# Will this change to a Trainium2 kernel pass its check?

The kernel runs 3 model parts in a row (fnetl, yuan, dsdec) on the 8 cores of one Trainium2 chip. It is written with Tile and Bass and kept as a source tree under src/, which a build step joins into one file. The check builds it, runs it in the instruction-level simulator with the race detector on, and compares the outputs with a reference. The source before the change passes.

## The change

~~~diff
--- a/src/schedule.py
+++ b/src/schedule.py
@@ -96,9 +96,9 @@
         ex.wait(m)
         yfinish.add(nc, a, banks, m)
     yfinish.rows(nc, a, banks)
-    ex.send(2, y1.rearrange("r p t c -> r p (t c)"), a["y_rows"][:].rearrange("p t c -> p (t c)"), GATHER, "R p x -> S R p x")
-    ex.wait(2)
-    yfinish.store(tc, y1, outs[1])
+    to_first(tc, ex, 2, y1, lambda r: y1[r], a["y_rows"][:])
+    with tc.If(nc.sync.partition_id() == 0):
+        yfinish.store(tc, y1, outs[1])
 def last_tokens(tc, a, s, ex, pool, cached, mlp):
     nc = tc.nc
     bulk = attend.Bulk(nc, a, pool)
@@ -167,14 +167,13 @@
     output.gate_up(tc, a, pool, lambda: mlp.take(4), lambda: mlp.take(2))
     s.advance("d_gu")
     output.down(tc, a)
-    ex.send(3, a["d_pall"][:], a["d_part"][:], GATHER, "R p k t -> S p R k t")
+    to_first(tc, ex, 3, a["d_pall"][:], lambda r: a["d_pall"][:, r], a["d_part"][:])
     mlp.take(len(mlp.pieces) - 8)
     bulk_send(a, ex, 0)
     mlp.rest()
     s.advance("d_down")
     bulk_rows(tc, a, ex, y1, outs)
     s.advance("b_rows")
-    ex.wait(3)
     output.final(tc, a, outs[2])
 def load_order(s, ins):
     fplan.loads(s, ins)
@@ -225,6 +224,7 @@
             with tc.If(nc.sync.partition_id() == 0):
                 nc.sync.dma_start(out=outs[0][:, :], in_=y0[:, :])
             dsdec(tc, a, s, ex, pool, cached, mlp)
-        with exchange(tc, [a["y_recvb0"][:], a["y_recvb1"][:], y1.rearrange("r p t c -> r p (t c)"), a["d_pall"][:]], 4) as ex, tc.manual_schedule(engines=ENGINES):
+        nc.gpsimd.memset(a["d_pall"][:], 0.0)
+        with exchange(tc, [a["y_recvb0"][:], a["y_recvb1"][:], y1, a["d_pall"][:]], 4) as ex, tc.manual_schedule(engines=ENGINES):
             ends(tc, a, s, ex, pool, mlp, y1, outs)
 
~~~

## Review

The diff replaces two ex.send calls with to_first and drops ex.wait(2) and ex.wait(3). This look starts from that name: where is to_first defined, which places call it already, and where are exchange, GATHER and the wait method set?

~~~text
$ grep -rnE 'to_first|exchange\(|GATHER|class Exchange|def wait|def send|def exchange' src
src/schedule.py:6:from src.common.first import to_first
src/schedule.py:20:GATHER, TO_EACH = "repeat", "rearrange"
src/schedule.py:38:    with exchange(tc, outs_of, len(outs_of)) as ex:
src/schedule.py:46:            ex.send(c, a[f"f_all{c}"][:], a[f"f_xT{c}"][:], GATHER, "R p k t -> S p R k t")
src/schedule.py:64:        ex.send(4, a["y_hall"][:], a["y_hsend"][:], GATHER, "R p k t -> S p R k t")
src/schedule.py:72:        to_first(tc, ex, 6, y0[:, :], lambda r: y0[80 * r : 80 * r + 80, :], a["f_y"][:])
src/schedule.py:78:        ex.send(3, a["y_xallb"][:], a["y_xb"][:], GATHER, "R p m t -> S p R m t")
src/schedule.py:79:        ex.send(4, a["y_stallb"][:], a["y_stb"][:], GATHER, "R p t -> S (R p) t")
src/schedule.py:99:    ex.send(2, y1.rearrange("r p t c -> r p (t c)"), a["y_rows"][:].rearrange("p t c -> p (t c)"), GATHER, "R p x -> S R p x")
src/schedule.py:109:    ex.send(0, a["y_malla"][:], a["y_mixa"][:], GATHER, "R p m t -> S p R m t")
src/schedule.py:114:    ex.send(1, a["y_xalla"][:], a["y_xa"][:], GATHER, "R p m t -> S p R m t")
src/schedule.py:115:    ex.send(5, a["y_stalla"][:], a["y_sta"][:], GATHER, "R p t -> S (R p) t")
src/schedule.py:117:    ex.send(2, a["y_mallb"][:], a["y_mixb"][:], GATHER, "R p m t -> S p R m t")
src/schedule.py:127:    ex.send(6, a["parts_in"][:], a["y_pa"][:], GATHER, "R p k t -> S p R k t")
src/schedule.py:162:    ex.send(9, a["parts_in"][:], a["d_opart"][:], GATHER, "R p k t -> S p R k t")
src/schedule.py:170:    ex.send(3, a["d_pall"][:], a["d_part"][:], GATHER, "R p k t -> S p R k t")
src/schedule.py:220:        with exchange(tc, windows, 10) as ex, tc.manual_schedule(engines=ENGINES):
src/schedule.py:228:        with exchange(tc, [a["y_recvb0"][:], a["y_recvb1"][:], y1.rearrange("r p t c -> r p (t c)"), a["d_pall"][:]], 4) as ex, tc.manual_schedule(engines=ENGINES):
src/common/first.py:8:def to_first(tc, ex, i, out, slot, src):
src/common/exchange.py:3:class Exchange:
src/common/exchange.py:6:    def send(self, i, out, src, kind, pattern):
src/common/exchange.py:8:    def wait(self, i):
src/common/exchange.py:12:def exchange(tc, outs, sends):
src/common/exchange.py:16:    with exchange(tc, [s[0] for s in sends], len(sends)) as ex:
~~~

The grep answered: to_first is defined at src/common/first.py:8 and was called before only at src/schedule.py:72; exchange and wait are in src/common/exchange.py. This look reads the definition: which semaphore does to_first wait on, and on which cores does data land?

~~~text
$ cat -n src/common/first.py | sed -n '1,40p'
1	from concourse import mybir
2	from concourse.replica_groups import get_dma_mask_from_physical, logical_to_physical_core_id
3	CORES_OF_NODE = 128
4	def route(arm):
5	    rank = arm.logical % 8
6	    first = logical_to_physical_core_id(arm.logical - rank, arm.node_id_4) % 8
7	    return rank, first, get_dma_mask_from_physical(arm.pa.phys, arm.pa.phys - arm.pa.pnc + first)
8	def to_first(tc, ex, i, out, slot, src):
9	    cc = ex.cc
10	    for arm in tc.SwitchCoreId([mybir.EngineType.Pool], n=CORES_OF_NODE):
11	        rank, first, mask = route(arm)
12	        cc.remote_dma(slot(rank), src, remote_sem=cc.sems[i], pid=first, routing_id=arm.pa.rid, dma_engine_mask=mask)
13	        if rank == 0:
14	            cc.wait_inc(cc.sems[i], 4 * 16 + 4 * 8, acquire=[out])
~~~

The same grep pointed to src/common/exchange.py:3-16 for Exchange, send, wait and exchange. This look asks what send and wait do there, and what exchange does with the list of outputs and with the number 4 in the changed hunk.

~~~text
$ cat -n src/common/exchange.py | sed -n '1,40p'
1	from contextlib import contextmanager
2	from src.common.base import ALL
3	class Exchange:
4	    def __init__(self, cc):
5	        self.cc, self.incs = cc, {}
6	    def send(self, i, out, src, kind, pattern):
7	        self.incs[i] = (self.cc.remote_dma_broadcast_einops(out, src, remote_sem=self.cc.sems[i], **{kind: pattern}), out)
8	    def wait(self, i):
9	        inc, out = self.incs[i]
10	        self.cc.wait_inc(self.cc.sems[i], inc, acquire=[out])
11	@contextmanager
12	def exchange(tc, outs, sends):
13	    with tc.collective(replica_groups=ALL, shared_outs=outs, sems=sends) as cc:
14	        yield Exchange(cc)
15	def share(tc, sends):
16	    with exchange(tc, [s[0] for s in sends], len(sends)) as ex:
17	        for i, one in enumerate(sends):
18	            ex.send(i, *one)
19	        for i in range(len(sends)):
20	            ex.wait(i)
~~~

first.py:10-14 calls wait_inc inside to_first, for rank 0 only, right behind the send, with count 96; exchange.py:8-10 calls it where Exchange.wait is called. Hazards: count 96 wrong, rank 0's wait_inc ahead of later sends, final reading zeros on other cores, the memset ordering. What surrounds the hunks of src/schedule.py from line 60 on?

~~~text
$ cat -n src/schedule.py | sed -n '60,122p'
60	        for k in range(8):
61	            qkv.fold(tc, a, "y_wq", k)
62	        ffinish.run(tc, a, pool, gated_waits(s, ex, CHUNKS, "parts", fmlp.received(a, CHUNKS - 1), "f_down"))
63	        enter.scaled(tc, a, pool)
64	        ex.send(4, a["y_hall"][:], a["y_hsend"][:], GATHER, "R p k t -> S p R k t")
65	        enter.residual(tc, a)
66	        ex.send(5, a["y_resin"][:].rearrange("p r m t -> p r (m t)"), a["y_rsend"][:].rearrange("p s d m t -> p (s d) (m t)"), TO_EACH, "R p S x -> S p R x")
67	        for w in "kv":
68	            for k in range(8):
69	                qkv.fold(tc, a, f"y_w{w}", k)
70	        for i in (4, 5):
71	            ex.wait(i)
72	        to_first(tc, ex, 6, y0[:, :], lambda r: y0[80 * r : 80 * r + 80, :], a["f_y"][:])
73	    s.gate("y0", a["y_hall"][:], "f_out")
74	def mlp_pieces(tc, a, ex, pool):
75	    def project():
76	        ex.wait(2)
77	        oproj.run(tc, a, "b")
78	        ex.send(3, a["y_xallb"][:], a["y_xb"][:], GATHER, "R p m t -> S p R m t")
79	        ex.send(4, a["y_stallb"][:], a["y_stb"][:], GATHER, "R p t -> S (R p) t")
80	    def scale():
81	        ex.wait(3)
82	        ex.wait(4)
83	        ymlp.scale_input(tc, a, pool, "b")
84	    mlp, banks = [project, scale], {}
85	    for j in range(6):
86	        mlp += [lambda j=j: ymlp.gate_b(tc, a, banks, j), lambda j=j: ymlp.up_b(tc, a, pool, banks, j)]
87	    return Filler(mlp + [lambda r=r, m=m: ymlp.down_b(tc, a, r, m) for m in range(2) for r in range(8)])
88	def bulk_send(a, ex, m):
89	    ex.send(m, a[f"y_recvb{m}"][:], a[f"y_partb{m}"][:], TO_EACH, "R p S t -> S p R t")
90	def bulk_rows(tc, a, ex, y1, outs):
91	    nc = tc.nc
92	    bulk_send(a, ex, 1)
93	    yfinish.tail(tc, a, outs[1])
94	    banks = yfinish.own(nc, a)
95	    for m in range(2):
96	        ex.wait(m)
97	        yfinish.add(nc, a, banks, m)
98	    yfinish.rows(nc, a, banks)
99	    ex.send(2, y1.rearrange("r p t c -> r p (t c)"), a["y_rows"][:].rearrange("p t c -> p (t c)"), GATHER, "R p x -> S R p x")
100	    ex.wait(2)
101	    yfinish.store(tc, y1, outs[1])
102	def last_tokens(tc, a, s, ex, pool, cached, mlp):
103	    nc = tc.nc
104	    bulk = attend.Bulk(nc, a, pool)
105	    attention = Filler(bulk.pieces())
106	    bank = attend.last_scores(nc, a)
107	    bulk.scores(0)
108	    attend.last_mix(nc, a, attend.last_weights(nc, a, pool, bank))
109	    ex.send(0, a["y_malla"][:], a["y_mixa"][:], GATHER, "R p m t -> S p R m t")
110	    attention.take(3)
111	    s.advance("y_attn")
112	    ex.wait(0)
113	    oproj.run(tc, a, "a")
114	    ex.send(1, a["y_xalla"][:], a["y_xa"][:], GATHER, "R p m t -> S p R m t")
115	    ex.send(5, a["y_stalla"][:], a["y_sta"][:], GATHER, "R p t -> S (R p) t")
116	    attention.rest()
117	    ex.send(2, a["y_mallb"][:], a["y_mixb"][:], GATHER, "R p m t -> S p R m t")
118	    s.advance("y_o")
119	    ex.wait(1)
120	    ex.wait(5)
121	    s.gate("x2", a["y_xalla"][:], "y_o")
122	    ymlp.scale_input(tc, a, pool, "a")
~~~

Lines 60-101 showed that yfinish.store followed wait(2) on each core, and that the new to_first sits in bulk_rows behind send 1. The diff's second hunk is around line 167. What stands in lines 156-230: the order of send 3, the two bulk sends and output.final, and where y1 and the tiles live?

~~~text
$ cat -n src/schedule.py | sed -n '156,230p'
156	    flat = a["d_ctx"][:].rearrange("p s k h -> p s (k h)")
157	    ex.send(8, a["d_ctxall"][:].rearrange("p r k h -> p r (k h)"), flat, TO_EACH, "R p S x -> S p R x")
158	    s.advance("d_ctx")
159	    mlp.take(3)
160	    ex.wait(8)
161	    output.mix(tc, a)
162	    ex.send(9, a["parts_in"][:], a["d_opart"][:], GATHER, "R p k t -> S p R k t")
163	    mlp.take(6)
164	    s.advance("d_mix")
165	    ex.wait(9)
166	def ends(tc, a, s, ex, pool, mlp, y1, outs):
167	    output.gate_up(tc, a, pool, lambda: mlp.take(4), lambda: mlp.take(2))
168	    s.advance("d_gu")
169	    output.down(tc, a)
170	    ex.send(3, a["d_pall"][:], a["d_part"][:], GATHER, "R p k t -> S p R k t")
171	    mlp.take(len(mlp.pieces) - 8)
172	    bulk_send(a, ex, 0)
173	    mlp.rest()
174	    s.advance("d_down")
175	    bulk_rows(tc, a, ex, y1, outs)
176	    s.advance("b_rows")
177	    ex.wait(3)
178	    output.final(tc, a, outs[2])
179	def load_order(s, ins):
180	    fplan.loads(s, ins)
181	    yplan.loads(s, ins)
182	    s.mark("x1")
183	    fplan.late_loads(s, ins)
184	    yplan.attention_weights(s, ins)
185	    s.mark("parts")
186	    yplan.gate_weights(s, ins)
187	    s.mark("y0")
188	    yplan.up_weights(s, ins)
189	    yplan.down_weights(s, ins)
190	    s.mark("x2")
191	    dplan.projections(s, ins)
192	    dplan.latents(s, ins, 0)
193	    dplan.latents(s, ins, 1)
194	    s.mark("x3")
195	    dplan.latents(s, ins, 2)
196	    dplan.ropes(s, ins)
197	    dplan.output(s, ins)
198	    s.mark("query")
199	    dplan.mlp(s, ins)
200	def program(tc, ins, outs):
201	    nc = tc.nc
202	    with tc.tile_pool(name="arena", bufs=1) as sbuf, tc.tile_pool(name="banks", bufs=8, space=bass.MemoryType.PSUM) as psum, tc.tile_pool(name="small", bufs=2) as small, tc.tile_pool(name="work", bufs=1) as work:
203	        pool = Scratch(small, work)
204	        a = Arena(tc, make_plan(), sbuf, psum)
205	        s = Stream(tc, a)
206	        load_order(s, ins)
207	        y0 = nc.dram_tensor("y0_all", [640, 1024], BF16)
208	        y1 = nc.dram_tensor("y1_all", [8, 128, 3, 256], BF16)[:, :, :, :]
209	        with tc.manual_schedule(engines=ENGINES):
210	            consts.build(tc, a)
211	            me = nc.gpsimd.partition_id()
212	            nc.gpsimd.dma_start(out=a["f_own"][:], in_=ins["fnetl_x"][bass.ds(me * 80, 80), :])
213	            consts.load(tc, a, ins)
214	            dtables.load(nc, nc.gpsimd, a, ins)
215	            ffinish.pads(nc, a)
216	            s.advance(None)
217	            s.advance("start")
218	            fnetl(tc, a, s, pool, ins, y0)
219	        windows = [a[n][:] for n in ("y_malla", "y_xalla", "y_mallb", "y_xallb", "y_stallb", "y_stalla", "parts_in", "d_qrecv", "d_ctxall")]
220	        with exchange(tc, windows, 10) as ex, tc.manual_schedule(engines=ENGINES):
221	            qkv.run(tc, a, pool)
222	            s.advance("y_qkv")
223	            cached, mlp = Filler(cache.pieces(tc, a)), mlp_pieces(tc, a, ex, pool)
224	            last_tokens(tc, a, s, ex, pool, cached, mlp)
225	            with tc.If(nc.sync.partition_id() == 0):
226	                nc.sync.dma_start(out=outs[0][:, :], in_=y0[:, :])
227	            dsdec(tc, a, s, ex, pool, cached, mlp)
228	        with exchange(tc, [a["y_recvb0"][:], a["y_recvb1"][:], y1.rearrange("r p t c -> r p (t c)"), a["d_pall"][:]], 4) as ex, tc.manual_schedule(engines=ENGINES):
229	            ends(tc, a, s, ex, pool, mlp, y1, outs)
~~~

Lines 166-178 and 228 showed the memset enters ahead of gate_up, down and the remaining mlp pieces, while d_pall is an arena tile. output.gate_up and output.final are called at lines 167 and 178. What do they read, and does final store on each core or only on core 0?

~~~text
$ cat -n src/dsdec/output.py | sed -n '1,60p'
1	from src.common.base import ALU, P
2	from src.common.gates import silu_times
3	from src.common.pe import chain
4	from src.common.rows import to_rows
5	from src.dsdec.config import B, CT, HEADS, HID, KT, T
6	from src.dsdec.normed import rms_columns
7	def mix(tc, a):
8	    nc = tc.nc
9	    bank = a.bank((P, HEADS, T))
10	    ctx = a["d_ctxall"][:].rearrange("p r (c b) h -> p r c b h", b=B)
11	    for h in range(HEADS):
12	        out = bank[:, h, :].rearrange("p (r b) -> p r b", b=B)
13	        chain(nc, out, ((a["d_wuv"][:, c, h, :], ctx[:, :, c, :, h]) for c in range(CT)))
14	    nc.vector.tensor_copy(a["d_mix"][:], bank[:])
15	    part = a.bank((P, KT, T))
16	    for o in range(KT):
17	        chain(nc, part[:, o, :], ((a.block("d_wo", h, o // 2, o % 2), a["d_mix"][:, h, :]) for h in range(HEADS)))
18	    nc.vector.tensor_copy(a["d_opart"][:], part[:])
19	def gate_up(tc, a, pool, first, second):
20	    nc = tc.nc
21	    bank = a.bank((P, KT, T))
22	    pairs = [(a["ident"][:], a["d_x"][:])] + [(a["ident"][:], a["parts_in"][:, r, :, :]) for r in range(8)]
23	    chain(nc, bank[:], pairs)
24	    nc.vector.tensor_copy(a["d_x4"][:], bank[:])
25	    rms_columns(nc, a, pool, a["d_x4"][:], a["d_h4"][:], "dsdec_g_m", first)
26	    banks = [a.bank((P, 6, T)) for _ in range(2)]
27	    for bank, w in zip(banks, ("d_wg", "d_wu")):
28	        for j in range(6):
29	            chain(nc, bank[:, j, :], ((a.at(w, k)[:, HID[j] : HID[j] + P], a["d_h4"][:, k, :]) for k in range(KT)))
30	    silu_times(nc, pool, a["d_hid"][:], banks[0][:], banks[1][:], "d_a")
31	    second()
32	def down(tc, a):
33	    nc = tc.nc
34	    part = a.bank((P, KT, T))
35	    for o in range(KT):
36	        chain(nc, part[:, o, :], ((a.block("d_wd", j, o // 2, o % 2), a["d_hid"][:, j, :]) for j in range(6)))
37	    nc.vector.tensor_copy(a["d_part"][:], part[:])
38	def final(tc, a, out):
39	    nc = tc.nc
40	    bank = a.bank((P, KT, T))
41	    chain(nc, bank[:], ((a["ident"][:], a["d_pall"][:, r, :, :]) for r in range(8)))
42	    nc.vector.tensor_tensor(a["d_yT"][:], bank[:], a["d_x4"][:], ALU.add)
43	    to_rows(nc, a, a["d_yT"], a["d_y"], T, (nc.vector.tensor_copy, nc.scalar.copy))
44	    nc.sync.dma_start(out=out[:, :], in_=a["d_y"][:])
~~~

output.py:41 reads all 8 slots of d_pall and line 44 stores on every core, so cores without delivered data read the memset's zeros. Open: where d_pall lies and who shares its bytes at the memset. The memset of the diff leads to the name d_pall: where in src are it, d_part, y_rows and the store declared?

~~~text
$ grep -rnE 'd_pall|d_part|y_rows|y_recvb|def (place|make_plan|overlay|store|tail)|class Arena|class Plan|parts_in' src
src/schedule.py:21:def make_plan():
src/schedule.py:89:    ex.send(m, a[f"y_recvb{m}"][:], a[f"y_partb{m}"][:], TO_EACH, "R p S t -> S p R t")
src/schedule.py:99:    ex.send(2, y1.rearrange("r p t c -> r p (t c)"), a["y_rows"][:].rearrange("p t c -> p (t c)"), GATHER, "R p x -> S R p x")
src/schedule.py:127:    ex.send(6, a["parts_in"][:], a["y_pa"][:], GATHER, "R p k t -> S p R k t")
src/schedule.py:132:    s.gate("x3", a["parts_in"][:], "y_down")
src/schedule.py:162:    ex.send(9, a["parts_in"][:], a["d_opart"][:], GATHER, "R p k t -> S p R k t")
src/schedule.py:170:    ex.send(3, a["d_pall"][:], a["d_part"][:], GATHER, "R p k t -> S p R k t")
src/schedule.py:219:        windows = [a[n][:] for n in ("y_malla", "y_xalla", "y_mallb", "y_xallb", "y_stallb", "y_stalla", "parts_in", "d_qrecv", "d_ctxall")]
src/schedule.py:228:        with exchange(tc, [a["y_recvb0"][:], a["y_recvb1"][:], y1.rearrange("r p t c -> r p (t c)"), a["d_pall"][:]], 4) as ex, tc.manual_schedule(engines=ENGINES):
src/common/arena.py:17:class Plan:
src/common/arena.py:32:    def place(self):
src/common/arena.py:45:class Arena:
src/common/places.py:2:    "ones": 0, "d_new": 256, "d_mix": 256, "d_pall": 256, "f_sin_t": 1280, "y_cos": 1280, "y_pta": 1280,
src/common/places.py:7:    "y_recvb0": 16768, "d_y": 16768, "y_wg.1": 17536, "y_recvb1": 21504, "y_wg.2": 23040, "d_h4": 26240,
src/common/places.py:8:    "y_tail": 26240, "y_wg.3": 28544, "d_x4": 30336, "y_rows": 31872, "d_part": 33408, "y_wu.0": 34048,
src/common/places.py:15:    "y_hall": 92288, "d_opart": 94080, "f_cos_d.0": 97408, "f_part0": 97408, "y_xb": 98176, "parts_in": 99200,
src/build.py:181:    def place(name):
src/dsdec/query.py:12:    steps += [(bank[:], a["ident"][:], a["parts_in"][:, r, :, :], False) for r in range(8)]
src/dsdec/output.py:22:    pairs = [(a["ident"][:], a["d_x"][:])] + [(a["ident"][:], a["parts_in"][:, r, :, :]) for r in range(8)]
src/dsdec/output.py:37:    nc.vector.tensor_copy(a["d_part"][:], part[:])
src/dsdec/output.py:41:    chain(nc, bank[:], ((a["ident"][:], a["d_pall"][:, r, :, :]) for r in range(8)))
src/dsdec/plan.py:61:    p.add("d_part", (P, KT, T), "d_down", "d_out")
src/dsdec/plan.py:62:    p.add("d_pall", (P, 8, KT, T), "d_gu", "d_out")
src/yuan/plan.py:53:    p.add("parts_in", (P, 8, KT, NEXT), "y_qkv", "d_gu")
src/yuan/plan.py:57:        p.add(f"y_recvb{m}", (P, 8, BULK), "d_gu", "b_rows")
src/yuan/plan.py:59:    p.add("y_rows", (P, 3, 256), "b_rows", "b_rows")
src/yuan/finish.py:14:        weave(nc, [(bank[:n, m, :], a[f"y_recvb{m}"][:, r, lo : lo + n], a["ident"][:], False) for r in range(8)])
src/yuan/finish.py:16:    nc.gpsimd.memset(a["y_rows"][:, 2, :], 0.0)
src/yuan/finish.py:18:        out = a["y_rows"][:n, t, :].rearrange("t (p m) -> t m p", m=2)
src/yuan/finish.py:20:def store(tc, gathered, out):
src/yuan/finish.py:26:def tail(tc, a, out):
~~~

d_pall is placed at byte 256 with d_mix and d_new (places.py:2) and is planned from d_gu to d_out (src/dsdec/plan.py:62). In src/common/arena.py, Plan starts at line 17 and Arena at line 45. How does a tile there get its bytes?

~~~text
$ cat -n src/common/arena.py | sed -n '1,80p'
1	from src.common.base import BF16, F32, P
2	from src.common.places import PLACES
3	SBUF_BYTES = 188 * 1024
4	BANK_BYTES = 2048
5	BANKS = 8
6	def size_of(dtype):
7	    return 4 if dtype == F32 else 2
8	class Buffer:
9	    def __init__(self, name, shape, dtype, first, last):
10	        self.name, self.shape, self.dtype, self.first, self.last, self.at = name, list(shape), dtype, first, last, None
11	        n = size_of(dtype)
12	        for s in self.shape[1:]:
13	            n *= s
14	        self.bytes = (n + 63) // 64 * 64
15	    def meets(self, other):
16	        return self.first <= other.last and other.first <= self.last
17	class Plan:
18	    def __init__(self, stages):
19	        self.stages = {s: i for i, s in enumerate(stages)}
20	        self.buffers, self.parts = {}, {}
21	    def add(self, name, shape, first, last, dtype=BF16, parts=1, axis=1):
22	        assert name not in self.parts, name
23	        self.parts[name] = parts
24	        shape = list(shape)
25	        if parts > 1:
26	            assert shape[axis] % parts == 0
27	            shape[axis] //= parts
28	        for i in range(parts):
29	            one = f"{name}.{i}" if parts > 1 else name
30	            born = first[i] if isinstance(first, tuple) else first
31	            self.buffers[one] = Buffer(one, shape, dtype, self.stages[born], self.stages[last])
32	    def place(self):
33	        buffers = list(self.buffers.values())
34	        assert PLACES.keys() == self.buffers.keys(), sorted(PLACES.keys() ^ self.buffers.keys())
35	        for b in buffers:
36	            b.at = PLACES[b.name]
37	            assert b.at + b.bytes <= SBUF_BYTES, f"{b.name} ends at {b.at + b.bytes}"
38	        for i, b in enumerate(buffers):
39	            for o in buffers[:i]:
40	                assert not (b.meets(o) and b.at < o.at + o.bytes and o.at < b.at + b.bytes), f"{b.name} and {o.name} collide"
41	    def free_after(self, name):
42	        b = self.buffers[name]
43	        older = [o.last for o in self.buffers.values() if o is not b and o.at < b.at + b.bytes and b.at < o.at + o.bytes and o.last < b.first]
44	        return max(older, default=-1)
45	class Arena:
46	    def __init__(self, tc, plan, sbuf, psum):
47	        self.tc, self.plan, self.sbuf, self.psum, self.tiles = tc, plan, sbuf, psum, {}
48	    def __getitem__(self, name):
49	        if name not in self.tiles:
50	            b = self.plan.buffers[name]
51	            self.tiles[name] = self.sbuf.tile(b.shape, b.dtype, name=name, offset=b.at)
52	        return self.tiles[name]
53	    def at(self, name, k):
54	        parts = self.plan.parts[name]
55	        if parts == 1:
56	            return self[name][:, k]
57	        per = self.plan.buffers[f"{name}.0"].shape[1]
58	        return self[f"{name}.{k // per}"][:, k % per]
59	    def block(self, name, k, b, m):
60	        width = self.plan.buffers[f"{name}.0"].shape[2]
61	        lo = 256 * b % width + m
62	        return self[f"{name}.{256 * b // width}"][:, k, lo : lo + 255 : 2]
63	    def bank(self, shape, dtype=F32, name="bank"):
64	        n = 1
65	        for s in shape[1:]:
66	            n *= s
67	        assert n * size_of(dtype) <= BANK_BYTES and shape[0] <= P
68	        return self.psum.tile(list(shape), dtype, name=name, tag="bank")
69	class Scratch:
70	    def __init__(self, small, work):
71	        self.small, self.work = small, work
72	    def tile(self, shape, dtype, name):
73	        n = size_of(dtype)
74	        for s in shape[1:]:
75	            n *= s
76	        return (self.work if n > 1024 else self.small).tile(shape, dtype, name=name)
~~~

arena.py:32-40 asserts that no two buffers whose stage windows meet share bytes, and d_pall keeps its place and stages, so placement is unchanged; the tile itself was already created where the exchange list is built. Next, from line 101: what does src/yuan/finish.py store do under the new If, and which writes of outs[1] does tail make outside it?

~~~text
$ cat -n src/yuan/finish.py | sed -n '1,50p'
1	from src.common.base import P
2	from src.common.pe import weave
3	from src.common.rows import to_rows
4	from src.yuan.config import BULK, NEXT
5	PIECES = ((0, P), (P, P), (2 * P, BULK - 2 * P))
6	def own(nc, a):
7	    banks = [a.bank((P, 2, P)) for _ in PIECES]
8	    for t, ((lo, n), bank) in enumerate(zip(PIECES, banks)):
9	        x = a["y_xb"][:, :, lo : lo + n] if t < 2 else a["y_xa"][:, :, :n]
10	        weave(nc, [(bank[:n, m, :], x[:, m, :], a["ident"][:], m == 0) for m in range(2)])
11	    return banks
12	def add(nc, a, banks, m):
13	    for (lo, n), bank in zip(PIECES, banks):
14	        weave(nc, [(bank[:n, m, :], a[f"y_recvb{m}"][:, r, lo : lo + n], a["ident"][:], False) for r in range(8)])
15	def rows(nc, a, banks):
16	    nc.gpsimd.memset(a["y_rows"][:, 2, :], 0.0)
17	    for t, ((_, n), bank) in enumerate(zip(PIECES, banks)):
18	        out = a["y_rows"][:n, t, :].rearrange("t (p m) -> t m p", m=2)
19	        (nc.vector.tensor_copy if t % 2 else nc.scalar.copy)(out, bank[:n, :, :])
20	def store(tc, gathered, out):
21	    src = gathered.rearrange("(j h) p t c -> t p h j c", h=2)
22	    for t, (lo, n) in enumerate(PIECES):
23	        for h in range(2):
24	            cols = out[lo : lo + n, 1024 * h : 1024 * (h + 1)].rearrange("p (j c) -> p j c", j=4)
25	            tc.nc.sync.dma_start(out=cols, in_=src[t, :n, h])
26	def tail(tc, a, out):
27	    nc = tc.nc
28	    to_rows(nc, a, a["d_x"], a["y_tail"], NEXT, (nc.vector.tensor_copy, nc.scalar.copy))
29	    nc.sync.dma_start(out=out[BULK:, :], in_=a["y_tail"][:])
~~~

store reads y1 only under the new If, while final reads d_pall on every core. Open: whether the collective orders the memset ahead of peers' writes, what acquire does when only one arm runs it, and whether 96 matches eight sends. From cc.remote_dma and cc.wait_inc in first.py: where does lib define them, collective and its shared_outs?

~~~text
$ grep -rnE 'def (remote_dma|wait_inc|collective|SwitchCoreId|remote_dma_broadcast_einops|__enter__collective)|shared_outs|acquire( |=|:)|remote_sem' lib/concourse
(library or docs, not printed)
~~~

The list in lib pointed to lib/concourse/bass.py:811 for the broadcast and to kernels under custom_comms, not to tc.collective, so acquire, ordering and 96 stay open. The calls in first.py:12-14 and exchange.py:13 lead on: what do the docs state about wait_inc, shared_outs and remote_dma increments?

~~~text
$ grep -rnE 'wait_inc|shared_outs|acquire|remote_dma\b|SwitchCoreId|dma_engine_mask' docs
(library or docs, not printed)
~~~

Which core's outputs are compared stays open, as does the basis of 96 in first.py:14. Does the changed kernel pass the check, given that outs[0] is already stored on core 0 alone at schedule.py:225-226?

## Verdict

1. The change sends y_rows and d_part to the first core through to_first instead of broadcasting; store runs on partition 0, final still on every core.
2. Before, wait(2) and wait(3) acquired y1 and d_pall on every core (exchange.py:8-10). Now to_first calls wait_inc for rank 0 only (first.py:13-14), with y1 and d_pall in acquire=, ahead of store and final.
3. Memory: d_pall keeps byte 256 (places.py:2) and stages d_gu to d_out (dsdec/plan.py:62), which arena.py:38-40 checks. The memset precedes the collective; d_pall is in shared_outs. That the opening signal waits for the memset is likely, not read.
4. Deadlock: rank 0's wait_inc on semaphore 3 now stands ahead of sends 0 and 1. Peers issue their part behind gate_up and down (schedule.py:167-170), ahead of their own wait for bulk data at line 96, so no cycle appears in those lines.
5. Count: 96 is 4*16 + 4*8 for eight senders; line 72 uses it with another shape. That increments do not depend on shape or SBUF destination is open, likely harmless.
6. Weightiest: other cores add zeros in final (output.py:41) and store a different outs[2] at line 44. outs[0] is stored on core 0 alone (schedule.py:225-226), so the comparison likely reads core 0, whose slots are complete. This stays open, but is weighed as passing.

Forecast: passes.

## The check

~~~text
tile_stack_fnetl_yuan_dsdec.py: 39 modules, 1452 lines
Relative error of output 0 in the simulator: 3.906e-03
Relative error of output 1 in the simulator: 7.314e-03
Relative error of output 2 in the simulator: 7.977e-03
1 passed
~~~

## What the pass rests on

The run passed, with outputs 0 to 2 within 8e-03, which does not show what protects final on cores 1 to 7. output.py:41 reads all slots of d_pall on every core, while first.py:12 delivers to the first core. Does the kernel fail with a bad read once the memset of d_pall is gone?

The memset of d_pall ahead of the last exchange gives cores 1 to 7 bytes written through that tile. Those cores receive no slot from to_first (first.py:12), yet final feeds all eight slots to the tensor-engine chain at output.py:41. Without the memset the bytes from 256 on still belong to earlier tiles such as d_mix (places.py:2, output.py:14), or were not written. The read check should then stop a worker other than worker 1 at the chain of final, as core 0 has its eight slots.

~~~diff
--- a/src/schedule.py
+++ b/src/schedule.py
@@ -224,7 +224,6 @@
             with tc.If(nc.sync.partition_id() == 0):
                 nc.sync.dma_start(out=outs[0][:, :], in_=y0[:, :])
             dsdec(tc, a, s, ex, pool, cached, mlp)
-        nc.gpsimd.memset(a["d_pall"][:], 0.0)
         with exchange(tc, [a["y_recvb0"][:], a["y_recvb1"][:], y1, a["d_pall"][:]], 4) as ex, tc.manual_schedule(engines=ENGINES):
             ends(tc, a, s, ex, pool, mlp, y1, outs)
 
~~~

Bad read: a worker among 2 to 8 should stop at output.py:41 on reading d_pall, with bytes uninitialized or potentially conflicting with an earlier tile at byte 256; worker 1 should raise no such error.

~~~text
tile_stack_fnetl_yuan_dsdec.py: 39 modules, 1451 lines
E   concourse.bass_interp.WorkerFailure: Worker process crashed during simulation: 2 (exit code 1), 3 (exit code 1), 4 (exit code 1), 5 (exit code 1), 6 (exit code 1), 7 (exit code 1), 8 (exit code 1)
E   Worker 2 raised RuntimeError: Attempt to read data for sbuf tensor d_pall_2797 (id: 242) accessed memory that's potentially conflicting with
E     - d_new_446 (debug: Some(OpDebugInfo(OpDebugInfoData { op_name: None, tensorizer_id: None, filename: Some("tile_stack_fnetl_yuan_dsdec.py"), lineno: Some(317), bass_funcname: Some("common_arena__Arena.__getitem__"), kernel_name: Some("test_tile_stack_fnetl_yuan_dsdec:timed_kernel"), 
E     - d_mix_2641 (debug: Some(OpDebugInfo(OpDebugInfoData { op_name: None, tensorizer_id: None, filename: Some("tile_stack_fnetl_yuan_dsdec.py"), lineno: Some(317), bass_funcname: Some("common_arena__Arena.__getitem__"), kernel_name: Some("test_tile_stack_fnetl_yuan_dsdec:timed_kernel"), 
E    [len(self.mem_ids) = 256]
E   caused by RuntimeError: in instruction I-3659: OpDebugInfo(OpDebugInfoData { op_name: None, tensorizer_id: None, filename: Some("tile_stack_fnetl_yuan_dsdec.py"), lineno: Some(421), bass_funcname: Some("common_pe__chain"), kernel_name: Some("test_tile_stack_fnetl_yuan_dsdec:timed_kernel"), 
E   (The other workers' errors are in this exception's `raised`, and on stderr.)
1 failed
~~~

## Why

In src/common/first.py, to_first sends d_part to the first core alone, while final at src/dsdec/output.py:41 reads all eight slots of d_pall on every core. The memset in src/schedule.py writes d_pall on the other cores too. With it the check passed; with that line alone removed, worker 2 failed in chain, reading d_pall over d_new and d_mix, placed at the same byte 256. Workers 2 to 8 are listed as crashed; that does not settle whether worker 1 would have raised. The runs do not isolate the place of the wait_inc, the count 96 or the If around store.

In these runs, final held where each core's d_pall had been written through d_pall, by broadcast or by memset and to_first, and failed where a core's bytes came from earlier tiles.

Read before the verdict: src/common/first.py:1-40, src/common/exchange.py:1-40, src/schedule.py:60-122, src/schedule.py:156-230, src/dsdec/output.py:1-60, src/common/arena.py:1-80, src/yuan/finish.py:1-50.
